# Will this change to a Trainium2 kernel pass its check?

The kernel runs 3 model parts in a row (switch, bloom560, glmedge) on the 8 cores of one Trainium2 chip. It is written with Tile and Bass and kept as a source tree under src/, which a build step joins into one file. The check builds it, runs it in the instruction-level simulator with the race detector on, and compares the outputs with a reference. The source before the change passes.

## The change

~~~diff
--- a/src/common/stream.py
+++ b/src/common/stream.py
@@ -21,4 +21,7 @@
         engine.wait_ge(sem, count)
 def rest(k, name):
     k.stream.load(getattr(k.a, name), k.a.first_column(name)[0:1, :], k.ins["bloom560_b_o"][0:1].unsqueeze(0))
+def resume(k):
+    k.act.wait(k.stream.queue, k.act.n)
+    k.dve.wait(k.stream.queue, k.dve.n)
 
--- a/src/switch/fallback.py
+++ b/src/switch/fallback.py
@@ -11,24 +11,21 @@
     for t in range(KT):
         nc.vector.tensor_scalar_mul(a.ft[:, t, :], turned[:, 128 * t : 128 * t + 128], a.gm1f[:, t : t + 1])
     nc.vector.memset(a.facc[:], 0.0)
-def expert(k, e):
-    nc, a, ins = k.nc, k.a, k.ins
-    gate, up = (ins[f"switch_w_{name}"][bass.ds(e, 1), :, :].rearrange("e (p k) f -> p (e k) f", p=128) for name in ("gate", "up"))
-    down = ins["switch_w_down"][bass.ds(e, 1), :, :].rearrange("e (k p) f -> p (e k) f", p=128)
-    for m in range(FT):
-        cols, out = slice(128 * m, 128 * m + 128), a.bank(3)
-        nc.sync.dma_start(out=a.fw[:, 0, :, :], in_=gate[:, :, cols])
-        nc.sync.dma_start(out=a.fw[:, 1, :, :], in_=up[:, :, cols])
-        nc.sync.dma_start(out=a.fd[:], in_=down[:, m, :])
-        for i in range(2):
-            chain(nc, out[:, 128 * i : 128 * i + 128], ((a.fw[:, i, t, :], a.ft[:, t, :]) for t in range(KT)))
-        nc.scalar.activation(a.frelu[:], out[:, 0:128], ACTF.Relu)
-        nc.vector.tensor_tensor(a.fhid[:], a.frelu[:], out[:, 128:256], op=ALU.mult)
-        for lo, hi in WIDE:
-            nc.tensor.matmul(a.ps[:, 2048 + lo : 2048 + hi], a.fhid[:], a.fd[:, lo:hi], start=m == 0, stop=m == FT - 1)
+def part(k, e, m):
+    nc, a, ins, out = k.nc, k.a, k.ins, k.a.bank(3)
+    columns = bass.ds(m * 128, 128)
+    for i, name in enumerate(("gate", "up")):
+        nc.sync.dma_start(out=a.fw[:, i, :, :], in_=ins[f"switch_w_{name}"][bass.ds(e, 1), :, columns].rearrange("e (p k) f -> p (e k) f", p=128))
+    nc.sync.dma_start(out=a.fd[:], in_=ins["switch_w_down"][bass.ds(e, 1), columns, :].rearrange("e p f -> p (e f)"))
+    for i in range(2):
+        chain(nc, out[:, 128 * i : 128 * i + 128], ((a.fw[:, i, t, :], a.ft[:, t, :]) for t in range(KT)))
+    nc.scalar.activation(a.frelu[:], out[:, 0:128], ACTF.Relu)
+    nc.vector.tensor_tensor(a.fhid[:], a.frelu[:], out[:, 128:256], op=ALU.mult)
     nc.vector.tensor_copy(a.fgate[:], a.gownf[:, bass.ds(e, 1)])
     for lo, hi in WIDE:
-        nc.vector.scalar_tensor_tensor(a.facc[:, lo:hi], a.ps[:, 2048 + lo : 2048 + hi], a.fgate[:], a.facc[:, lo:hi], op0=ALU.mult, op1=ALU.add)
+        y = a.ps[:, 2048 + lo : 2048 + hi]
+        nc.tensor.matmul(y, a.fhid[:], a.fd[:, lo:hi], start=True, stop=True)
+        nc.vector.scalar_tensor_tensor(a.facc[:, lo:hi], y, a.fgate[:], a.facc[:, lo:hi], op0=ALU.mult, op1=ALU.add)
 def add(k):
     nc, a = k.nc, k.a
     nc.vector.tensor_copy(a.fterm[:, 0, :], a.facc[:])
@@ -42,7 +39,7 @@
 def fallback(k, flag):
     with k.tc.If(flag != 0, preferred_fallthrough_block=False):
         tokens(k)
-        with k.tc.For_i(0, E, 1) as e:
-            expert(k, e)
+        with k.tc.For_i(0, E, 1) as e, k.tc.For_i(0, FT, 1) as m:
+            part(k, e, m)
         add(k)
 
--- a/src/switch/route.py
+++ b/src/switch/route.py
@@ -7,40 +7,46 @@
     g, st, a = k.ins["switch_gates"], k.stream, k.a
     st.load(a.gall, a.gall[:], g[:, :].rearrange("(p i) c -> p i c", i=8))
     st.load(a.gown, a.gown[:], src(g, k.pid_sp * 256, (2048, 4), (8, 32), (1, 8)))
-def sender(k):
+def masks(k):
     nc, a, v, dve, ps = k.nc, k.a, k.nc.vector, k.dve, k.a.bank(7)
     v.tensor_copy(a.gownf[:], a.gown[:])
-    dve.wait(nc.tensor, dve(v.tensor_scalar(a.mown[:], a.gown[:], 0.0, None, op0=ALU.not_equal)))
-    k.pe.wait(v, k.pe(nc.tensor.matmul(ps[:, 0:8], a.below[:], a.mown[:], start=True, stop=True)))
-    warm(k, 6, 9)
-    dve.wait(v, dve(v.scalar_tensor_tensor(a.rank[:], ps[:, 0:8], 1.0, a.mown[:], op0=ALU.add, op1=ALU.mult)))
+    v.tensor_scalar(a.mall[:], a.gall[:], 0.0, None, op0=ALU.not_equal)
+    dve.wait(v, dve(v.tensor_scalar(a.counti[:, 1:2], a.counti[:, 0:1], 2, 7, op0=ALU.logical_shift_right, op1=ALU.bitwise_and)))
+    v.tensor_copy(a.core[:], a.counti[:, 1:2])
+    v.tensor_scalar(a.mown[:], a.gown[:], 0.0, None, op0=ALU.not_equal)
+    dve.wait(v, dve(v.tensor_reduce(a.sums[:], a.mall[:].rearrange("p i c -> p c i"), axis=AX.X, op=ALU.add)))
+    v.tensor_copy(a.mine[:, 0:1], a.sums[:, bass.ds(k.pid, 1)])
+    dve.wait(v, dve(v.tensor_scalar(a.owner[:], a.count[:, 0:8].unsqueeze(2).broadcast_to([128, 8, 16]), a.core[:], None, op0=ALU.is_equal)))
+    dve.wait(nc.tensor, dve(v.tensor_tensor(a.split[:], a.owner[:, :, 0:8], a.sums[:].unsqueeze(1).broadcast_to([128, 8, 8]), op=ALU.mult)))
+    warm(k, 6, 2)
+    nc.tensor.matmul(ps[:, 0:8], a.below[:], a.mown[:], start=True, stop=True)
+    nc.tensor.matmul(ps[:, 16:17], a.owner[:].rearrange("p d j -> p (d j)"), a.mine[:, 0:1], start=True, stop=True)
+    k.pe.wait(v, k.pe(nc.tensor.matmul(ps[0:1, 64:128], a.ones[:, 0:1], a.split[:].rearrange("p r c -> p (r c)"), start=True, stop=True)))
+def sender(k):
+    nc, a, v, dve, pe, ps = k.nc, k.a, k.nc.vector, k.dve, k.pe, k.a.bank(7)
+    warm(k, 6, 3)
+    dve(v.tensor_copy(a.nrowb[:, 0:1], ps[:, 16:17]))
+    v.tensor_copy(a.nrow[:, 0:1], ps[:, 16:17])
+    v.tensor_copy(a.cnt[0:1, :], ps[0:1, 64:128])
+    ranks = dve(v.scalar_tensor_tensor(a.rank[:], ps[:, 0:8], 1.0, a.mown[:], op0=ALU.add, op1=ALU.mult))
+    dve.wait(nc.tensor, ranks)
+    before = pe(nc.tensor.matmul(ps[:, 17:18], a.blocks[:], a.nrowb[:, 0:1], start=True, stop=True))
+    dve.wait(v, ranks)
     dve.wait(v, dve(v.tensor_scalar(a.rank[:], a.rank[:], -1.0, None, op0=ALU.add)))
     wide = lambda x: x.unsqueeze(2).broadcast_to([128, 8, 16])
     for h in range(2):
         sel, pos = a.sel[:, h, :].rearrange("p (c j) -> p c j", c=8), a.pos16[:, h, :].unsqueeze(1).broadcast_to([128, 8, 16])
         last = v.tensor_tensor(sel, wide(a.rank[:]), pos, op=ALU.is_equal)
-    dve.wait(v, dve(last))
+    dve(last)
+    pe.wait(v, before)
+    v.tensor_copy(a.nrow[:, 1:2], ps[:, 17:18])
+    overflow(k)
+def gated(k):
+    a, v = k.a, k.nc.vector
     for h in range(2):
         sel, selg = (x[:, h, :].rearrange("p (c j) -> p c j", c=8) for x in (a.sel, a.selg))
-        last = v.tensor_tensor(selg, sel, wide(a.gown[:]), op=ALU.mult)
-    return dve(last)
-def counts(k):
-    nc, a, v, dve, pe, ps = k.nc, k.a, k.nc.vector, k.dve, k.pe, k.a.bank(7)
-    v.tensor_scalar(a.mall[:], a.gall[:], 0.0, None, op0=ALU.not_equal)
-    dve.wait(v, dve(v.tensor_scalar(a.counti[:, 1:2], a.counti[:, 0:1], 2, 7, op0=ALU.logical_shift_right, op1=ALU.bitwise_and)))
-    v.tensor_copy(a.core[:], a.counti[:, 1:2])
-    dve.wait(v, dve(v.tensor_reduce(a.sums[:], a.mall[:].rearrange("p i c -> p c i"), axis=AX.X, op=ALU.add)))
-    v.tensor_copy(a.mine[:, 0:1], a.sums[:, bass.ds(k.pid, 1)])
-    dve.wait(v, dve(v.tensor_scalar(a.owner[:], a.count[:, 0:8].unsqueeze(2).broadcast_to([128, 8, 16]), a.core[:], None, op0=ALU.is_equal)))
-    dve.wait(nc.tensor, dve(v.tensor_tensor(a.split[:], a.owner[:, :, 0:8], a.sums[:].unsqueeze(1).broadcast_to([128, 8, 8]), op=ALU.mult)))
-    nc.tensor.matmul(ps[:, 16:17], a.owner[:].rearrange("p d j -> p (d j)"), a.mine[:, 0:1], start=True, stop=True)
-    pe.wait(v, pe(nc.tensor.matmul(ps[0:1, 64:128], a.ones[:, 0:1], a.split[:].rearrange("p r c -> p (r c)"), start=True, stop=True)))
-    v.tensor_copy(a.nrow[:, 0:1], ps[:, 16:17])
-    v.tensor_copy(a.cnt[0:1, :], ps[0:1, 64:128])
-    dve.wait(nc.tensor, dve(v.tensor_copy(a.nrowb[:, 0:1], ps[:, 16:17])))
-    pe.wait(v, pe(nc.tensor.matmul(ps[:, 17:18], a.blocks[:], a.nrowb[:, 0:1], start=True, stop=True)))
-    dve(v.tensor_copy(a.nrow[:, 1:2], ps[:, 17:18]))
-    overflow(k)
+        last = v.tensor_tensor(selg, sel, a.gown[:].unsqueeze(2).broadcast_to([128, 8, 16]), op=ALU.mult)
+    return k.dve(last)
 def receiver(k):
     a, v, dve = k.a, k.nc.vector, k.dve
     dve.wait(v, dve.n)
--- a/src/switch/sections.py
+++ b/src/switch/sections.py
@@ -3,7 +3,7 @@
 from src.common import columns, constants
 from src.common.norm import LN_EXP
 from src.common.order import finished, section
-from src.common.stream import landed, rest
+from src.common.stream import landed, resume
 from src.common.warm import touch, warm
 from src.switch import attention, experts, front, load, outproj, qkv, route
 def attend(k):
@@ -91,6 +91,7 @@
         k.pool.wait(nc.scalar, zeros)
         k.pool.wait(nc.tensor, late)
         attention.Attention(k, x, ones, {0: [*keys, (k.dve, own)], 1: [(k.act, first_v)]}).run()
+        resume(k)
 def dispatch(k):
     a = k.a
     with section(
@@ -99,20 +100,21 @@
         act="ps zeros junk_s rr h1",
         dve="ps gown gownf mown rank sel pos16 selg gall mall sums mine core owner split nrow nrowb cnt ncmax row16 same16 counti gm1 gm1f val compact count comb expand h1 rr",
     ):
+        bloom_load.load_up(k, (0, 1))
+        route.masks(k)
         route.sender(k)
-        route.counts(k)
         finished(k, k.dve, "flag")
-        constants.build_rows(k)
-        k.dve(k.nc.vector.tensor_copy(a.gm1f[:], a.gm1[:]))
         outproj.begin(k)
-        rest(k, "mix1")
-        bloom_load.load_up(k, (0, 1))
         touch(k, pe="wo1", act="sent", dve="h1", bank=6, spare=5)
-        warm(k, 6, 3)
+        warm(k, 6, 2)
         ticks = outproj.project(k)
         outproj.select(k, ticks)
         finished(k, k.act, "sent")
         finished(k, k.dve, "sent")
+        resume(k)
+        constants.build_rows(k)
+        route.gated(k)
+        k.dve(k.nc.vector.tensor_copy(a.gm1f[:], a.gm1[:]))
         route.turn(k, route.receiver(k))
 def expert(k):
     nc, a = k.nc, k.a
@@ -126,7 +128,6 @@
         touch(k, pe="compact", act="hc relu1", dve="hid1")
         warm(k, 5, 5)
         tail = k.pool(nc.gpsimd.memset(a.hid1[:, :, experts.SLOTS :], 0.0))
-        rest(k, "sent")
         got_down = load.load_expert(k, "down")
         bloom_load.load_out_projection(k)
         bloom_load.load_up(k, (3, 4, 5))
~~~

## Review

The change moves gate masks ahead, splits the fallback expert into parts, and replaces two rest calls by resume. It edits src/common/stream.py, where rest and the new resume stand. This look asks what rest does, what stream.queue is, and which semaphore counts the stream holds.

~~~text
$ cat -n src/common/stream.py | sed -n '1,60p'
1	RING = 16
2	class Stream:
3	    def __init__(self, tc):
4	        self.queue = tc.nc.sync
5	        self.ring = [tc.alloc_semaphore(f"load{i}") for i in range(RING)]
6	        self.next, self.counts, self.done = 0, [0] * RING, {}
7	    def reset(self):
8	        self.counts, self.done = [0] * RING, {}
9	    def load(self, tensor, out, in_):
10	        i = self.next
11	        self.next = (i + 1) % RING
12	        sem = self.ring[i]
13	        if self.counts[i]:
14	            self.queue.wait_ge(sem, self.counts[i])
15	        self.queue.dma_start(out=out, in_=in_).then_inc(sem, 16)
16	        self.counts[i] += 16
17	        self.done.setdefault((sem, self.counts[i]), []).append(tensor[:])
18	        return sem, self.counts[i]
19	def landed(engine, *tickets):
20	    for sem, count in tickets:
21	        engine.wait_ge(sem, count)
22	def rest(k, name):
23	    k.stream.load(getattr(k.a, name), k.a.first_column(name)[0:1, :], k.ins["bloom560_b_o"][0:1].unsqueeze(0))
~~~

stream.py shows that rest is a load by the sync queue into row 0 of the first column of a tile. This look asks how order.py defines section and finished, and where engine counters wait.

~~~text
$ cat -n src/common/order.py | sed -n '1,32p'
1	from contextlib import contextmanager
2	class Counter:
3	    def __init__(self, tc, name, engine):
4	        self.sem, self.engine, self.n = tc.alloc_semaphore(name), engine, 0
5	        self.seen = {}
6	    def __call__(self, ins, by=1):
7	        ins.then_inc(self.sem, by)
8	        self.n += by
9	        return self.n
10	    def wait(self, engine, tick):
11	        if tick > self.seen.get(engine, 0):
12	            engine.wait_ge(self.sem, tick)
13	            self.seen[engine] = tick
14	    def reset(self):
15	        self.n, self.seen = 0, {}
16	def finished(k, counter, *names):
17	    k.early.setdefault((counter.sem, counter.n), []).extend(getattr(k.a, x)[:] for x in names)
18	@contextmanager
19	def section(k, name, **uses):
20	    counters = dict(pe=k.pe, act=k.act, dve=k.dve, pool=k.pool)
21	    for c in counters.values():
22	        c.reset()
23	    k.stream.reset()
24	    k.early, done = {}, {}
25	    with k.tc.tile_critical(name=name, done=done):
26	        yield
27	        for which, names in uses.items():
28	            c = counters[which]
29	            assert c.n, (name, which)
30	            done.setdefault((c.sem, c.n), []).extend(getattr(k.a, x)[:] for x in names.split())
31	        for key, tensors in (*k.early.items(), *k.stream.done.items()):
32	            done.setdefault(key, []).extend(tensors)
~~~

order.py shows that section resets the four counters and the stream, and hands Tile a done map from semaphore counts (final counts, early ones from finished, and those of the loads) to tiles, while order inside is by hand. This look asks what dispatch and expert hold in the second half of src/switch/sections.py, before the change.

~~~text
$ cat -n src/switch/sections.py | sed -n '76,138p'
76	        for b in range(3):
77	            x.out(1, b)
78	        landed(nc.tensor, got_w[qkv.V])
79	        keys[0][0].wait(nc.tensor, keys[0][1])
80	        qkv.project_v(k, 0, x, range(2))
81	        second_k = qkv.project(k, qkv.K, 1, x)
82	        queries = qkv.queries(k, 0, first_q, on_act=True)
83	        k.dve.wait(nc.vector, sides)
84	        own = qkv.own(k, 0, queries)
85	        first_v = qkv.project_v(k, 0, x, range(2, 4))
86	        keys.append(qkv.keys(k, 1, second_k, on_act=True))
87	        first_v = qkv.values(k, 0, first_v, ones)
88	        for ticket in got_b:
89	            nc.vector.wait_ge(*ticket)
90	        k.pool.wait(nc.vector, zeros)
91	        k.pool.wait(nc.scalar, zeros)
92	        k.pool.wait(nc.tensor, late)
93	        attention.Attention(k, x, ones, {0: [*keys, (k.dve, own)], 1: [(k.act, first_v)]}).run()
94	def dispatch(k):
95	    a = k.a
96	    with section(
97	        k, "switch_dispatch",
98	        pe="ps ident selg compact xo got1 wo1 sel h1 zeros below mown owner mine ones split blocks nrowb",
99	        act="ps zeros junk_s rr h1",
100	        dve="ps gown gownf mown rank sel pos16 selg gall mall sums mine core owner split nrow nrowb cnt ncmax row16 same16 counti gm1 gm1f val compact count comb expand h1 rr",
101	    ):
102	        route.sender(k)
103	        route.counts(k)
104	        finished(k, k.dve, "flag")
105	        constants.build_rows(k)
106	        k.dve(k.nc.vector.tensor_copy(a.gm1f[:], a.gm1[:]))
107	        outproj.begin(k)
108	        rest(k, "mix1")
109	        bloom_load.load_up(k, (0, 1))
110	        touch(k, pe="wo1", act="sent", dve="h1", bank=6, spare=5)
111	        warm(k, 6, 3)
112	        ticks = outproj.project(k)
113	        outproj.select(k, ticks)
114	        finished(k, k.act, "sent")
115	        finished(k, k.dve, "sent")
116	        route.turn(k, route.receiver(k))
117	def expert(k):
118	    nc, a = k.nc, k.a
119	    with section(
120	        k, "switch_experts",
121	        pe="ps sent_in compact hc w_e_gate w_e_up hid1 w_e_down expand eo zeros",
122	        act="ps zeros gm1f hc relu1 eo back wraw2 ga2f wqkv2",
123	        dve="ps gm1f hc relu1 hid1 eo back alibi2 slope2 ga2 gx2 gm2 bm2 ga2f gx2f gm2f bm2f wqkv2 wext2",
124	        pool="hid1 alibi2",
125	    ):
126	        touch(k, pe="compact", act="hc relu1", dve="hid1")
127	        warm(k, 5, 5)
128	        tail = k.pool(nc.gpsimd.memset(a.hid1[:, :, experts.SLOTS :], 0.0))
129	        rest(k, "sent")
130	        got_down = load.load_expert(k, "down")
131	        bloom_load.load_out_projection(k)
132	        bloom_load.load_up(k, (3, 4, 5))
133	        ready = experts.compaction(k)
134	        aside = prepare.alongside(k)
135	        hid = experts.gate_up(k, ready, aside)
136	        for _ in aside:
137	            pass
138	        experts.expand(k, hid, experts.down(k, hid, tail, got_down))
~~~

The dispatch section loads mix1 by rest before load_up, and expert does the same with sent; after the change resume follows the attention run, and receiver follows gated. This look asks where the pages in docs explain done and a critical section.

~~~text
$ grep -rnE 'tile_critical|done=' docs
(library or docs, not printed)
~~~

The grep pointed to 02-tile.md, lines 118 to 160, as the page on critical sections and done. This look asks what Tile orders at entry and what it requires of a read or write inside.

~~~text
$ cat -n docs/trainium-docs/programming-models/02-tile.md | sed -n '116,168p'
(library or docs, not printed)
~~~

The page says that with done= Tile keeps a body instruction back until earlier work on the tensors it touches is over. Order among the body's own instructions is left to the kernel, by waits and drains. This look asks how the routing in src/switch/route.py ran before the change.

~~~text
$ cat -n src/switch/route.py | sed -n '1,73p'
1	import concourse.bass as bass
2	from src.common.arena import BF
3	from src.common.kernel import ALU, AX, src
4	from src.common.warm import warm
5	from src.switch.config import SLOTS, WINDOW
6	def load_gates(k):
7	    g, st, a = k.ins["switch_gates"], k.stream, k.a
8	    st.load(a.gall, a.gall[:], g[:, :].rearrange("(p i) c -> p i c", i=8))
9	    st.load(a.gown, a.gown[:], src(g, k.pid_sp * 256, (2048, 4), (8, 32), (1, 8)))
10	def sender(k):
11	    nc, a, v, dve, ps = k.nc, k.a, k.nc.vector, k.dve, k.a.bank(7)
12	    v.tensor_copy(a.gownf[:], a.gown[:])
13	    dve.wait(nc.tensor, dve(v.tensor_scalar(a.mown[:], a.gown[:], 0.0, None, op0=ALU.not_equal)))
14	    k.pe.wait(v, k.pe(nc.tensor.matmul(ps[:, 0:8], a.below[:], a.mown[:], start=True, stop=True)))
15	    warm(k, 6, 9)
16	    dve.wait(v, dve(v.scalar_tensor_tensor(a.rank[:], ps[:, 0:8], 1.0, a.mown[:], op0=ALU.add, op1=ALU.mult)))
17	    dve.wait(v, dve(v.tensor_scalar(a.rank[:], a.rank[:], -1.0, None, op0=ALU.add)))
18	    wide = lambda x: x.unsqueeze(2).broadcast_to([128, 8, 16])
19	    for h in range(2):
20	        sel, pos = a.sel[:, h, :].rearrange("p (c j) -> p c j", c=8), a.pos16[:, h, :].unsqueeze(1).broadcast_to([128, 8, 16])
21	        last = v.tensor_tensor(sel, wide(a.rank[:]), pos, op=ALU.is_equal)
22	    dve.wait(v, dve(last))
23	    for h in range(2):
24	        sel, selg = (x[:, h, :].rearrange("p (c j) -> p c j", c=8) for x in (a.sel, a.selg))
25	        last = v.tensor_tensor(selg, sel, wide(a.gown[:]), op=ALU.mult)
26	    return dve(last)
27	def counts(k):
28	    nc, a, v, dve, pe, ps = k.nc, k.a, k.nc.vector, k.dve, k.pe, k.a.bank(7)
29	    v.tensor_scalar(a.mall[:], a.gall[:], 0.0, None, op0=ALU.not_equal)
30	    dve.wait(v, dve(v.tensor_scalar(a.counti[:, 1:2], a.counti[:, 0:1], 2, 7, op0=ALU.logical_shift_right, op1=ALU.bitwise_and)))
31	    v.tensor_copy(a.core[:], a.counti[:, 1:2])
32	    dve.wait(v, dve(v.tensor_reduce(a.sums[:], a.mall[:].rearrange("p i c -> p c i"), axis=AX.X, op=ALU.add)))
33	    v.tensor_copy(a.mine[:, 0:1], a.sums[:, bass.ds(k.pid, 1)])
34	    dve.wait(v, dve(v.tensor_scalar(a.owner[:], a.count[:, 0:8].unsqueeze(2).broadcast_to([128, 8, 16]), a.core[:], None, op0=ALU.is_equal)))
35	    dve.wait(nc.tensor, dve(v.tensor_tensor(a.split[:], a.owner[:, :, 0:8], a.sums[:].unsqueeze(1).broadcast_to([128, 8, 8]), op=ALU.mult)))
36	    nc.tensor.matmul(ps[:, 16:17], a.owner[:].rearrange("p d j -> p (d j)"), a.mine[:, 0:1], start=True, stop=True)
37	    pe.wait(v, pe(nc.tensor.matmul(ps[0:1, 64:128], a.ones[:, 0:1], a.split[:].rearrange("p r c -> p (r c)"), start=True, stop=True)))
38	    v.tensor_copy(a.nrow[:, 0:1], ps[:, 16:17])
39	    v.tensor_copy(a.cnt[0:1, :], ps[0:1, 64:128])
40	    dve.wait(nc.tensor, dve(v.tensor_copy(a.nrowb[:, 0:1], ps[:, 16:17])))
41	    pe.wait(v, pe(nc.tensor.matmul(ps[:, 17:18], a.blocks[:], a.nrowb[:, 0:1], start=True, stop=True)))
42	    dve(v.tensor_copy(a.nrow[:, 1:2], ps[:, 17:18]))
43	    overflow(k)
44	def receiver(k):
45	    a, v, dve = k.a, k.nc.vector, k.dve
46	    dve.wait(v, dve.n)
47	    v.tensor_scalar(a.val[:, 0, :], a.row16[:], a.nrow[:, 0:1], None, op0=ALU.is_lt)
48	    dve.wait(v, dve(v.tensor_scalar(a.val[:, 1, :], a.row16[:], a.nrow[:, 1:2], 1.0, op0=ALU.add, op1=ALU.add)))
49	    dve.wait(v, dve(v.tensor_tensor(a.val[:, 0, :], a.val[:, 0, :], a.val[:, 1, :], op=ALU.mult)))
50	    dve.wait(v, dve(v.tensor_scalar(a.val[:, 0, :], a.val[:, 0, :], -1.0, None, op0=ALU.add)))
51	    v.tensor_scalar(a.compact[:, 0, :], a.count[:], a.val[:, 0, 0:1], None, op0=ALU.is_equal)
52	    return dve(v.tensor_scalar(a.compact[:, 1, :], a.count[:], a.val[:, 0, 1:2], None, op0=ALU.is_equal))
53	def overflow(k):
54	    a, v, dve = k.a, k.nc.vector, k.dve
55	    one = lambda i: a.ncmax[0:1, i : i + 1]
56	    v.tensor_reduce(one(9), a.cnt[0:1, :], axis=AX.X, op=ALU.max)
57	    dve.wait(v, dve(v.tensor_reduce(a.ncmax[0:1, 0:8], a.cnt[0:1, :].rearrange("p (r c) -> p c r", c=8), axis=AX.X, op=ALU.add)))
58	    dve.wait(v, dve(v.tensor_reduce(one(8), a.ncmax[0:1, 0:8], axis=AX.X, op=ALU.max)))
59	    dve.wait(v, dve(v.tensor_scalar(one(8), one(8), float(SLOTS), None, op0=ALU.is_gt)))
60	    dve.wait(v, dve(v.tensor_scalar(one(9), one(9), float(WINDOW), None, op0=ALU.is_gt)))
61	    dve.wait(v, dve(v.tensor_tensor(one(10), one(8), one(9), op=ALU.max)))
62	    dve(v.tensor_copy(a.flag[0:1, 0:1], one(10)))
63	def turn(k, ready):
64	    nc, a, v = k.nc, k.a, k.nc.vector
65	    bank = a.bank(7, dtype=BF)
66	    k.dve.wait(nc.tensor, ready)
67	    for h in range(2):
68	        nc.tensor.transpose(bank[:, 128 * h : 128 * h + 128], a.selg[:, h, :], a.ident[:])
69	        for s in range(2):
70	            last = nc.tensor.transpose(bank[:, 256 + 256 * s + 128 * h : 384 + 256 * s + 128 * h], a.compact[:, h, 128 * s : 128 * s + 128], a.ident[:])
71	    k.pe.wait(v, k.pe(last))
72	    v.tensor_copy(a.comb[:].rearrange("p h t -> p (h t)"), bank[:, 0:256])
73	    k.dve(v.tensor_copy(a.expand[:].rearrange("p s h t -> p (s h t)"), bank[:, 256:768]))
~~~

Line 40 of route.py made nc.tensor wait for nrowb, which comes after sel in DVE order, and the new sender makes it wait just for ranks, ahead of sel. Hazards so far: sel at PE, selg at turn, ps bank 7, queue blocking by resume, fallback tiles. This look asks what src/switch/outproj.py waits for.

~~~text
$ cat -n src/switch/outproj.py | sed -n '1,40p'
1	from src.common.arena import BF
2	from src.common.kernel import ACTF, ALU
3	from src.common.norm import mean_square
4	from src.common.warm import warm
5	from src.switch.config import D, EPS
6	WIDE = ((0, 512), (512, 768))
7	def begin(k):
8	    for lo, hi in WIDE:
9	        k.nc.tensor.matmul(k.a.ps[:, lo:hi], k.a.ident[:], k.a.xo[:, lo:hi], start=True, stop=False)
10	def project(k):
11	    nc, a = k.nc, k.a
12	    ticks = []
13	    for lo, hi in WIDE:
14	        for r in range(8):
15	            last = nc.tensor.matmul(a.ps[:, lo:hi], a.got1[:, r, :], a.wo1[:, r, lo:hi], start=False, stop=r == 7)
16	        ticks.append(k.pe(last))
17	    return ticks
18	def select(k, ticks):
19	    nc, a, pe, act, dve = k.nc, k.a, k.pe, k.act, k.dve
20	    v, s = nc.vector, nc.scalar
21	    for i, (lo, hi) in enumerate(WIDE):
22	        pe.wait(s, ticks[i])
23	        squared = act(mean_square(nc, s, a.junk_s[:, lo:hi], a.ps[:, lo:hi], D, a.rr[:, i : i + 1]))
24	    act.wait(v, squared)
25	    dve.wait(s, dve(v.tensor_scalar(a.rr[:, 0:1], a.rr[:, 0:1], a.rr[:, 1:2], EPS, op0=ALU.add, op1=ALU.add)))
26	    act.wait(s, act(s.activation(a.rr[:, 0:1], a.rr[:, 0:1], ACTF.Ln)))
27	    rstd = act(s.activation(a.rr[:, 0:1], a.rr[:, 0:1], ACTF.Exp, scale=-0.5))
28	    warm(k, 6, 6)
29	    act.wait(v, rstd)
30	    act.wait(s, rstd)
31	    wide = dve(v.tensor_scalar_mul(a.h1[:, 0:512], a.ps[:, 0:512], a.rr[:, 0:1]))
32	    act.wait(nc.tensor, act(s.activation(a.h1[:, 512:D], a.ps[:, 512:D], ACTF.Copy, scale=a.rr[:, 0:1])))
33	    for lo, hi in WIDE[::-1]:
34	        if lo == 0:
35	            dve.wait(nc.tensor, wide)
36	        for h, eng, c, copy in ((1, v, dve, v.tensor_copy), (0, s, act, s.copy)):
37	            rows = a.ps[:, 1024 * (h + 1) + lo : 1024 * (h + 1) + hi]
38	            pe.wait(eng, pe(nc.tensor.matmul(rows, a.sel[:, h, :], a.h1[:, lo:hi], start=True, stop=True)))
39	            c(copy(a.sent[:, h, lo:hi], rows))
40	    warm(k, 6, 9)
~~~

In select, PE waits for an ACT tick at line 32, ACT waits at line 25 for a DVE tick issued after sel, so sel stays ordered before line 38. This look asks what constants.build_rows writes and reads, and on which engines, since it moves after select.

~~~text
$ cat -n src/common/constants.py | sed -n '1,56p'
1	import concourse.bass as bass
2	from src.common.arena import BF, C0, F32, stack
3	from src.common.columns import NT
4	from src.common.kernel import ALU
5	PLAN = stack(
6	    C0,
7	    ("vrows", [128], BF), ("vquads", [512], BF),
8	    ("cols", [NT], F32),
9	    ("ga1", [6], BF), ("gm1", [6], BF), ("ga1f", [6], F32), ("gm1f", [6], F32),
10	    ("ident", [128], BF),
11	    ("flip", [128], BF),
12	    ("below", [128], BF),
13	    ("blocks", [128], BF),
14	    ("ones", [128], BF),
15	    ("zeros", [512], BF),
16	    ("same16", [16], BF),
17	    ("side", [4], F32),
18	    ("sides", [2], F32),
19	)
20	ALL = "side ident flip below blocks ones zeros count pos16 counti"
21	def ramp(k, tile, fill, compare, pattern, base=0, step=1):
22	    return k.nc.gpsimd.affine_select(out=tile, in_=tile, pattern=pattern, compare_op=compare, fill=fill, base=base, channel_multiplier=step)
23	def begin(k):
24	    a, g, pool = k.a, k.nc.gpsimd, k.pool
25	    g.memset(a.zeros[:], 0.0)
26	    g.memset(a.side[:], 1.0)
27	    pool.wait(g, pool(g.memset(a.ident[:], 0.0)))
28	    ramp(k, a.ident[:], 1.0, ALU.not_equal, [[-1, 128]])
29	    for i in range(3):
30	        base, step = (-64, 1) if i == 1 else (63, -1)
31	        last = ramp(k, a.side[:, i : i + 1], 0.0, ALU.is_ge, [[0, 1]], base=base, step=step)
32	    return pool(last)
33	def build(k):
34	    a, g, pool = k.a, k.nc.gpsimd, k.pool
35	    for tile in (a.flip, a.below, a.blocks):
36	        g.memset(tile[:], 0.0)
37	    early = pool(g.memset(a.ones[:], 1.0))
38	    pool.wait(g, early)
39	    ramp(k, a.flip[:], 1.0, ALU.not_equal, [[1, 128]], base=-127)
40	    ramp(k, a.below[:], 1.0, ALU.is_ge, [[-1, 128]])
41	    ramp(k, a.blocks[:], 0.0625, ALU.is_ge, [[-16, 8], [0, 16]])
42	    g.iota(a.counti[:, 0:192], pattern=[[1, 192]], base=0, channel_multiplier=0)
43	    pool.wait(g, pool(g.iota(a.counti[:, 192:256], pattern=[[1, 64]], base=128, channel_multiplier=0)))
44	    pool.wait(g, pool(g.tensor_copy(a.count[:], a.counti[:])))
45	    pool.wait(g, pool(g.iota(a.counti[:, 0:32], pattern=[[16, 2], [1, 16]], base=0, channel_multiplier=0)))
46	    pool.wait(g, pool(g.tensor_copy(a.pos16[:].rearrange("p a j -> p (a j)"), a.counti[:, 0:32])))
47	    return pool(g.iota(a.counti[:, 0:1], pattern=[[0, 1]], base=0, channel_multiplier=1))
48	def sides(k, early):
49	    k.pool.wait(k.nc.vector, early)
50	    return k.dve(k.nc.vector.tensor_copy(k.a.sides[:], k.a.side[:, bass.ds(k.half, 2)]))
51	def build_rows(k):
52	    a, v, dve = k.a, k.nc.vector, k.dve
53	    dve.wait(v, dve(v.tensor_scalar(a.counti[:, 0:1], a.counti[:, 0:1], 15, None, op0=ALU.bitwise_and)))
54	    dve.wait(v, dve(v.tensor_copy(a.row16[:, 0:1], a.counti[:, 0:1])))
55	    v.tensor_scalar(a.same16[:], a.count[:, 0:16], a.row16[:, 0:1], None, op0=ALU.is_equal)
56	    return dve(v.tensor_scalar(a.row16[:, 1:2], a.row16[:, 0:1], 16.0, None, op0=ALU.add))
~~~

build_rows is DVE work with its own waits: line 53 overwrites counti after masks has read it, and receiver waits on dve.n for row16. This look asks how fallback.py ran before, which tiles and banks it uses, and which flag guards it.

~~~text
$ cat -n src/switch/fallback.py | sed -n '1,47p'
1	import concourse.bass as bass
2	from src.common.arena import BF
3	from src.common.kernel import ACTF, ALU, chain
4	from src.switch.config import E, FT, KT
5	from src.switch.outproj import WIDE
6	def tokens(k):
7	    nc, a = k.nc, k.a
8	    turned = a.bank(2, dtype=BF)[:, 0:768]
9	    for t in range(KT):
10	        nc.tensor.transpose(turned[:, 128 * t : 128 * t + 128], a.h1[:, t::KT], a.ident[:])
11	    for t in range(KT):
12	        nc.vector.tensor_scalar_mul(a.ft[:, t, :], turned[:, 128 * t : 128 * t + 128], a.gm1f[:, t : t + 1])
13	    nc.vector.memset(a.facc[:], 0.0)
14	def expert(k, e):
15	    nc, a, ins = k.nc, k.a, k.ins
16	    gate, up = (ins[f"switch_w_{name}"][bass.ds(e, 1), :, :].rearrange("e (p k) f -> p (e k) f", p=128) for name in ("gate", "up"))
17	    down = ins["switch_w_down"][bass.ds(e, 1), :, :].rearrange("e (k p) f -> p (e k) f", p=128)
18	    for m in range(FT):
19	        cols, out = slice(128 * m, 128 * m + 128), a.bank(3)
20	        nc.sync.dma_start(out=a.fw[:, 0, :, :], in_=gate[:, :, cols])
21	        nc.sync.dma_start(out=a.fw[:, 1, :, :], in_=up[:, :, cols])
22	        nc.sync.dma_start(out=a.fd[:], in_=down[:, m, :])
23	        for i in range(2):
24	            chain(nc, out[:, 128 * i : 128 * i + 128], ((a.fw[:, i, t, :], a.ft[:, t, :]) for t in range(KT)))
25	        nc.scalar.activation(a.frelu[:], out[:, 0:128], ACTF.Relu)
26	        nc.vector.tensor_tensor(a.fhid[:], a.frelu[:], out[:, 128:256], op=ALU.mult)
27	        for lo, hi in WIDE:
28	            nc.tensor.matmul(a.ps[:, 2048 + lo : 2048 + hi], a.fhid[:], a.fd[:, lo:hi], start=m == 0, stop=m == FT - 1)
29	    nc.vector.tensor_copy(a.fgate[:], a.gownf[:, bass.ds(e, 1)])
30	    for lo, hi in WIDE:
31	        nc.vector.scalar_tensor_tensor(a.facc[:, lo:hi], a.ps[:, 2048 + lo : 2048 + hi], a.fgate[:], a.facc[:, lo:hi], op0=ALU.mult, op1=ALU.add)
32	def add(k):
33	    nc, a = k.nc, k.a
34	    nc.vector.tensor_copy(a.fterm[:, 0, :], a.facc[:])
35	    nc.vector.tensor_tensor(a.fterm[:, 1, :], a.facc[:], a.fterm[:, 0, :], op=ALU.subtract)
36	    for i in range(2):
37	        for lo, hi in WIDE:
38	            nc.tensor.matmul(a.ps[:, lo:hi], a.ident[:], a.fterm[:, i, lo:hi], start=False, stop=i == 1, skip_group_check=True)
39	    nc.vector.memset(a.comb[:], 0.0)
40	def read_flag(k):
41	    return k.nc.values_load(k.a.flag[0:1, 0:1], min_val=0, max_val=1)
42	def fallback(k, flag):
43	    with k.tc.If(flag != 0, preferred_fallthrough_block=False):
44	        tokens(k)
45	        with k.tc.For_i(0, E, 1) as e:
46	            expert(k, e)
47	        add(k)
~~~

The fallback body lies outside a section. Open is the fallback loop: this look asks where the docs handle For_i nesting and m * 128 offsets.

~~~text
$ grep -rnE 'nested .*For_i|For_i.*nested|inner loop|nested loop|ds\([a-z]+ \* [0-9A-Za-z_]+' docs
(library or docs, not printed)
~~~

This look asks what 02-tile.md says of For_i and its modes.

~~~text
$ cat -n docs/trainium-docs/programming-models/02-tile.md | sed -n '315,394p'
(library or docs, not printed)
~~~

The page on For_i covers the loop modes; it advises against nesting dynamic loops where that can be avoided, because they consume registers. This look asks how the library builds a loop variable times a number and more than one dynamic slice in one access.

~~~text
$ grep -rnE 'bass\.ds\([a-z_]+ \* |\[bass\.ds\([^]]*bass\.ds\(|ds\(i \* ' lib/concourse
(library or docs, not printed)
~~~

In the example at integration.py line 3339 the start of a dynamic slice is a value derived from partition_id(), not a loop variable, times a number. Closed on read lines: sel, selg, rank, bank 7, counti, both resume waits. Open is the support for the nested loop with two register offsets. The question is whether the changed kernel passes.

## Verdict

1. The change drops both rest loads, adds resume waits on nc.sync, moves load_up (0, 1) first in dispatch, reorders routing, and makes the fallback a nested loop.
2. sel: route.py line 40 made PE wait for a DVE tick after sel. Now PE waits at ranks, before sel. outproj.py line 25 makes ACT wait for a later DVE tick, and line 32 makes PE wait for ACT, so line 38 reads finished sel.
3. selg and row16: receiver (line 46) waits for dve.n after gated and build_rows; turn waits for its tick (line 66).
4. Bank 7: ranks is the tick of the last of four DVE reads, of columns 16:17 (twice), 64:128 and 0:8, so the matmul into 17:18 starts after them. overflow starts after cnt is waited for.
5. counti: masks reads column 0:1 and makes nc.vector wait for the tick of that instruction before constants.py line 53 overwrites it.
6. resume waits for ticks already issued; no later load feeds them, so no cycle was found.
7. Fallback: each part is scaled and added to facc. The nested loop with two register offsets stays open: discouraged but not forbidden, likely accepted. This weighs most.

Forecast: passes.

## The check

~~~text
tile_stack_switch_bloom560_glmedge.py: 40 modules, 1755 lines
Relative error of output 0 in the simulator: 4.139e-03
Relative error of output 1 in the simulator: 6.875e-03
Relative error of output 2 in the simulator: 7.987e-03
1 passed
~~~

## What the pass rests on

The check printed 1 passed, with relative errors of at most 7.987e-03, so the nested loop with two register offsets was accepted by the build. This look asks at which lines the new sender writes nrowb, waits on ranks and reads nrowb on PE, and what stands between them.

~~~text
$ cat -n src/switch/route.py | sed -n '10,50p'
10	def masks(k):
11	    nc, a, v, dve, ps = k.nc, k.a, k.nc.vector, k.dve, k.a.bank(7)
12	    v.tensor_copy(a.gownf[:], a.gown[:])
13	    v.tensor_scalar(a.mall[:], a.gall[:], 0.0, None, op0=ALU.not_equal)
14	    dve.wait(v, dve(v.tensor_scalar(a.counti[:, 1:2], a.counti[:, 0:1], 2, 7, op0=ALU.logical_shift_right, op1=ALU.bitwise_and)))
15	    v.tensor_copy(a.core[:], a.counti[:, 1:2])
16	    v.tensor_scalar(a.mown[:], a.gown[:], 0.0, None, op0=ALU.not_equal)
17	    dve.wait(v, dve(v.tensor_reduce(a.sums[:], a.mall[:].rearrange("p i c -> p c i"), axis=AX.X, op=ALU.add)))
18	    v.tensor_copy(a.mine[:, 0:1], a.sums[:, bass.ds(k.pid, 1)])
19	    dve.wait(v, dve(v.tensor_scalar(a.owner[:], a.count[:, 0:8].unsqueeze(2).broadcast_to([128, 8, 16]), a.core[:], None, op0=ALU.is_equal)))
20	    dve.wait(nc.tensor, dve(v.tensor_tensor(a.split[:], a.owner[:, :, 0:8], a.sums[:].unsqueeze(1).broadcast_to([128, 8, 8]), op=ALU.mult)))
21	    warm(k, 6, 2)
22	    nc.tensor.matmul(ps[:, 0:8], a.below[:], a.mown[:], start=True, stop=True)
23	    nc.tensor.matmul(ps[:, 16:17], a.owner[:].rearrange("p d j -> p (d j)"), a.mine[:, 0:1], start=True, stop=True)
24	    k.pe.wait(v, k.pe(nc.tensor.matmul(ps[0:1, 64:128], a.ones[:, 0:1], a.split[:].rearrange("p r c -> p (r c)"), start=True, stop=True)))
25	def sender(k):
26	    nc, a, v, dve, pe, ps = k.nc, k.a, k.nc.vector, k.dve, k.pe, k.a.bank(7)
27	    warm(k, 6, 3)
28	    dve(v.tensor_copy(a.nrowb[:, 0:1], ps[:, 16:17]))
29	    v.tensor_copy(a.nrow[:, 0:1], ps[:, 16:17])
30	    v.tensor_copy(a.cnt[0:1, :], ps[0:1, 64:128])
31	    ranks = dve(v.scalar_tensor_tensor(a.rank[:], ps[:, 0:8], 1.0, a.mown[:], op0=ALU.add, op1=ALU.mult))
32	    dve.wait(nc.tensor, ranks)
33	    before = pe(nc.tensor.matmul(ps[:, 17:18], a.blocks[:], a.nrowb[:, 0:1], start=True, stop=True))
34	    dve.wait(v, ranks)
35	    dve.wait(v, dve(v.tensor_scalar(a.rank[:], a.rank[:], -1.0, None, op0=ALU.add)))
36	    wide = lambda x: x.unsqueeze(2).broadcast_to([128, 8, 16])
37	    for h in range(2):
38	        sel, pos = a.sel[:, h, :].rearrange("p (c j) -> p c j", c=8), a.pos16[:, h, :].unsqueeze(1).broadcast_to([128, 8, 16])
39	        last = v.tensor_tensor(sel, wide(a.rank[:]), pos, op=ALU.is_equal)
40	    dve(last)
41	    pe.wait(v, before)
42	    v.tensor_copy(a.nrow[:, 1:2], ps[:, 17:18])
43	    overflow(k)
44	def gated(k):
45	    a, v = k.a, k.nc.vector
46	    for h in range(2):
47	        sel, selg = (x[:, h, :].rearrange("p (c j) -> p c j", c=8) for x in (a.sel, a.selg))
48	        last = v.tensor_tensor(selg, sel, a.gown[:].unsqueeze(2).broadcast_to([128, 8, 16]), op=ALU.mult)
49	    return k.dve(last)
50	def receiver(k):
~~~

The lines show nrowb written by DVE at line 28, the wait of PE for ranks at line 32, and the matmul that reads nrowb at line 33, with three warm matmuls ahead. Is line 32 what orders lines 28 and 33?

Line 32 of src/switch/route.py makes nc.tensor wait for ranks, the DVE tick of line 31. It guards the read of nrowb by the matmul of line 33 against its write at line 28. The last earlier PE wait on DVE in these functions is for split at line 20, ahead of that write. Without line 32 just the duration of the three warm matmuls keeps the read late. The race detector should then report nrowb as written by DVE and read by PE with no order; an earlier read of stale bytes is less likely.

~~~diff
--- a/src/switch/route.py
+++ b/src/switch/route.py
@@ -29,7 +29,6 @@
     v.tensor_copy(a.nrow[:, 0:1], ps[:, 16:17])
     v.tensor_copy(a.cnt[0:1, :], ps[0:1, 64:128])
     ranks = dve(v.scalar_tensor_tensor(a.rank[:], ps[:, 0:8], 1.0, a.mown[:], op0=ALU.add, op1=ALU.mult))
-    dve.wait(nc.tensor, ranks)
     before = pe(nc.tensor.matmul(ps[:, 17:18], a.blocks[:], a.nrowb[:, 0:1], start=True, stop=True))
     dve.wait(v, ranks)
     dve.wait(v, dve(v.tensor_scalar(a.rank[:], a.rank[:], -1.0, None, op0=ALU.add)))
~~~

The kernel should fail with a data race: the race detector should report RaceCondition on nrowb, with the DVE write of line 28 and the PE matmul of line 32 in src/switch/route.py.

~~~text
tile_stack_switch_bloom560_glmedge.py: 40 modules, 1754 lines
E   concourse.bass_interp.WorkerRaceCondition: Worker process crashed during simulation: 1 (exit code 1), 2 (exit code 1), 3 (exit code 1), 4 (exit code 1), 5 (exit code 1), 6 (exit code 1), 7 (exit code 1), 8 (exit code 1)
E   Worker 1 raised bass_rust.RaceCondition: Single-core race (core 0)
E   READ(timed_kernel/nrowb_167) without proper synchronization with prior op WRITE(timed_kernel/nrowb_167) which is DVE instruction #81, but this READ is only synchronized with DVE instructions through #80.
E   Prior Instruction I-1117 : DVE TensorCopy wait:S[load1]>=16 out=[dt.bfloat16@timed_kernel/nrowb_167_set:[[2, 128], [1, 1]]] in=[dt.float32@ps_set+3600:[[4096, 128], [1, 1]]]  update:S[dve]++1 layer=timed_kernel
E   Current Instruction I-1121 :  PE Matmult out=[dt.float32@ps_set+3601:[[4096, 128], [1, 1]]] in=[dt.bfloat16@timed_kernel/nrowb_167_set:[[2, 128], [1, 1]], dt.bfloat16@timed_kernel/blocks_104_set:[[128, 128], [1, 128]]] start_tensor_calc=True stop_tensor_calc=True tile_size=(128, 128) tile_position=(0, 0)  update:S[pe]++1 layer=timed_kernel
E   Prior WRITE AP: PhysicalAccessPattern(ap=[[2, 128], [1, 1]], offset=0, dtype=dt.bfloat16, dynamic_ap_info=None, memref='timed_kernel/nrowb_167', memsetref='timed_kernel/nrowb_167_set', shape_register=None, bass_ap=None)
E   Current READ AP: PhysicalAccessPattern(ap=[[2, 128], [1, 1]], offset=0, dtype=dt.bfloat16, dynamic_ap_info=None, memref='timed_kernel/nrowb_167', memsetref='timed_kernel/nrowb_167_set', shape_register=None, bass_ap=None)
E   Shadow view of prior WRITE:463
E   Shadow view of current READ:463
E   Prior Instruction Traceback:
E     File "test_sim_stack_switch_bloom560_glmedge.py", line 1161, in test_tile_stack_switch_bloom560_glmedge
E       _rtest()
E     File "test_sim_stack_switch_bloom560_glmedge.py", line 867, in test_tile_stack_switch_bloom560_glmedge
E       _ret = tile_stack_switch_bloom560_glmedge_kernel(tc, ins, outs)
E     File "src/main.py:29, in tile_stack_switch_bloom560_glmedge_kernel
E       schedule__run(k)
E     File "src/schedule.py:14, in schedule__run
E       switch_sections__dispatch(k)
E     File "src/switch/sections.py:105, in switch_sections__dispatch
E       switch_route__sender(k)
E     File "src/switch/route.py:28, in switch_route__sender
E       dve(v.tensor_copy(a.nrowb[:, 0:1], ps[:, 16:17]))
E   Current Instruction Traceback:
E     File "test_sim_stack_switch_bloom560_glmedge.py", line 1161, in test_tile_stack_switch_bloom560_glmedge
E       _rtest()
E     File "test_sim_stack_switch_bloom560_glmedge.py", line 867, in test_tile_stack_switch_bloom560_glmedge
E       _ret = tile_stack_switch_bloom560_glmedge_kernel(tc, ins, outs)
E     File "src/main.py:29, in tile_stack_switch_bloom560_glmedge_kernel
E       schedule__run(k)
E     File "src/schedule.py:14, in schedule__run
E       switch_sections__dispatch(k)
E     File "src/switch/sections.py:105, in switch_sections__dispatch
E       switch_route__sender(k)
E     File "src/switch/route.py:32, in switch_route__sender
E       before = pe(nc.tensor.matmul(ps[:, 17:18], a.blocks[:], a.nrowb[:, 0:1], start=True, stop=True))
E   caused by RuntimeError: in instruction I-1121: OpDebugInfo(OpDebugInfoData { op_name: None, tensorizer_id: None, filename: Some("tile_stack_switch_bloom560_glmedge.py"), lineno: Some(1413), bass_funcname: Some("switch_route__sender"), kernel_name: Some("test_tile_stack_switch_bloom560_glmedge:timed_kernel"), 
E   (The other workers' errors are in this exception's `raised`, and on stderr.)
1 failed
~~~

## Why

In the changed src/switch/route.py, DVE copies a column of ps into nrowb at line 28 and issues the later tick ranks at line 31. At line 32 PE waits for that tick on the dve semaphore before the matmul of line 33 reads nrowb. By 02-tile.md, ordering the instructions of a tile_critical body against each other is left to the kernel. With line 32 the check printed 1 passed. Without it, worker 1 raised RaceCondition: the write of nrowb was DVE instruction #81, and the PE read was synchronized with DVE only through #80. The runs do not isolate sel, the resume waits, the earlier load_up or the nested loop.

In both passing versions PE waited, before reading nrowb, for a DVE tick no earlier than the copy into it; the changed version raced without that wait.

Read before the verdict: src/common/stream.py:1-60, src/common/order.py:1-32, src/switch/sections.py:76-138, docs/trainium-docs/programming-models/02-tile.md:116-168, src/switch/route.py:1-73, src/switch/outproj.py:1-40, src/common/constants.py:1-56, src/switch/fallback.py:1-47, docs/trainium-docs/programming-models/02-tile.md:315-394.
